# Will this change to a Trainium2 kernel pass its check?

The kernel runs 3 model parts in a row (glmedge, zamba, falcon3) on the 8 cores of one Trainium2 chip. It is written with Tile and Bass and kept as a source tree under src/, which a build step joins into one file. The check builds it, runs it in the instruction-level simulator with the race detector on, and compares the outputs with a reference. The source before the change passes.

## The change

~~~diff
--- a/src/falcon3/setup.py
+++ b/src/falcon3/setup.py
@@ -13,8 +13,9 @@
     for q in range(4):
         quarter = slice(32 * q, 32 * q + 32)
         pool.tensor_copy(t("fold")[quarter, :], t("ident")[quarter, quarter])
-    pool.memset(t("pay3")[:], 0.0)
+    for name in ("pay3", "qall", "y3g", "land"):
+        pool.memset(t(name)[:], 0.0)
 def zeros(k):
-    for name in ("qbd", "pbd", "qall", "y3g", "land"):
-        k.pool.memset(k.t(name)[:], 0.0)
+    k.dve.memset(k.t("qbd")[:], 0.0)
+    k.dve.tick(k.dve.memset(k.t("pbd")[:], 0.0))
 
--- a/src/order1.py
+++ b/src/order1.py
@@ -46,13 +46,13 @@
     x.gather(t("x1g1")[:], t("pay1")[:])
     with section(k, "project2") as do:
         do(ffn.stats, 0)
+        do(project.product, 2)
         do(ffn.gate, 0, 0)
-        do(project.product, 2)
+        do(project.pack, 2)
         do(ffn.up, 0, 0)
-        do(project.pack, 2)
         do(taps.spread)
     x.gather(t("x1g2")[:], t("pay2")[:])
-    issue("loads3", [k.stream.hold("pay0"), *load.ffn(k, "gate", 1), *load.ffn(k, "up", 1), *load.down(k)])
+    issue("loads3", [k.stream.hold("pay0"), *load.ffn(k, "gate", 1), k.stream.hold("pay2"), *load.ffn(k, "up", 1), *load.down(k)])
     issue("loads4", [*load2.first(k), *load2.gate(k)])
     with section(k, "ffn01") as do:
         do(ffn.stats, 1)
--- a/src/order2.py
+++ b/src/order2.py
@@ -33,7 +33,8 @@
         do(inproj.narrow, 1)
         do(taps.columns, 0)
         do(steps.rows, 0)
-        do(steps.values, 0)
+        do(steps.scaled, 0)
+        do(steps.skipped, 0)
         do(inproj.values, 1)
         do(steps.widths, 1)
         do(scan.fades, 0, 0)
@@ -52,17 +53,19 @@
         do(gate.turn, 0)
         do(taps.columns, 1)
         do(steps.rows, 1)
-        do(steps.values, 1)
+        do(steps.scaled, 1)
+        do(steps.skipped, 1)
         do(gate.out, 0, 0, 1, 2, 3)
     x.scatter(t("recv0")[:], t("part0")[:])
     x.rows(0, 0, t("res20")[:])
     with section(k, "hand") as do:
+        do(scan.fades, 1, 0)
+        do(scan.links, 1, 0)
         do(inproj.stats, 2)
         do(inproj.narrow, 2)
+        do(setup3.zeros)
         do(inproj.values, 2)
         do(steps.widths, 2)
-        do(scan.fades, 1, 0)
-        do(scan.links, 1, 0)
         do(taps.weigh, 2)
         do(inproj.gate, 2)
         do(gate.leave, 0)
@@ -72,7 +75,6 @@
     x.gather(t("h3g")[:], t("pay3")[:])
     for b in (1, 2):
         x.rows(0, b, t(f"res2{b}")[:])
-    setup3.zeros(k)
     issue("loads7", load3.values(k))
     with section(k, "products3") as do:
         do(scan.mix, 1, 0)
@@ -85,7 +87,8 @@
         do(steps.rows, 2)
         do(scan.fades, 2, 0)
         do(scan.links, 2, 0)
-        do(steps.values, 2)
+        do(steps.scaled, 2)
+        do(steps.skipped, 2)
         do(gate.turn, 1)
         do(qkv3.products)
         do(keys.keys, 1)
--- a/src/zamba/plan.py
+++ b/src/zamba/plan.py
@@ -30,12 +30,12 @@
     a.place("tapped", m.A3 + 7680, [P, c.WIDE])
     a.place("pgT", m.A3 + 9984, [64, 2, 3, P])
     a.place("runT", m.A3 + 11520, [72, 3, P])
-    a.place("vdt", m.A5 + 8192, [P, 3, 8, 64])
     a.place("mT", m.A7, [P, c.OCH, P])
     a.place("step", m.A7 + 1024, [P, 16, 8], F32)
     a.place("dsp", m.A9 + 1024, [P, 3, 24])
     a.place("rsp", m.A9 + 1184, [P, 72])
     a.place("pg", m.A7 + 3072, [P, P])
     for b in range(c.BLOCKS):
+        a.place(f"vdt{b}", m.A5 + 8192 + b * 1024, [P, 8, 64])
         a.place(f"res3{b}", m.A7 + 1536 + b * 512, [P, 256])
 
--- a/src/zamba/scan.py
+++ b/src/zamba/scan.py
@@ -40,7 +40,7 @@
     k.pe.wait(*now.get(f"mask{i}"), *now.get(f"vdt{r}"))
     for h in range(8):
         out = k.acc.f32[:, h * 64 : (h + 1) * 64]
-        mm = k.pe.matmul(out, lhsT=mask[:, h, :], rhs=t("vdt")[:, r, h, :], start=r == h == 0, stop=r == b and h == 7)
+        mm = k.pe.matmul(out, lhsT=mask[:, h, :], rhs=t(f"vdt{r}")[:, h, :], start=r == h == 0, stop=r == b and h == 7)
     full = k.pe.tick(mm)
     now.post(f"mask{i} read", full)
     now.post("acc", full)
--- a/src/zamba/steps.py
+++ b/src/zamba/steps.py
@@ -46,16 +46,20 @@
     ready = k.dve.tick(k.dve.tensor_copy(k.t("runT")[:, b, :], bank.bf[0:72, 0:P]))
     bank.free(ready)
     now.post(f"runT{b}", ready)
-def values(k, b):
+def wide(a):
+    return a.unsqueeze(2).broadcast_to([P, 8, 64])
+def scaled(k, b):
     t, now = k.t, k.now
+    k.dve.wait(*now.get("val"), *now.get("dt"))
     v = t("val")[:].rearrange("p (h e) -> p h e", h=8)
-    wide = lambda a: a.unsqueeze(2).broadcast_to([P, 8, 64])
-    k.dve.wait(*now.get("val"), *now.get("dt"))
-    ready = k.dve.tick(k.dve.tensor_tensor(t("vdt")[:, b, :, :], v, wide(t("step")[:, 4, :]), ALU.mult))
+    ready = k.dve.tick(k.dve.tensor_tensor(t(f"vdt{b}")[:], v, wide(t("step")[:, 4, :]), ALU.mult))
     now.post("vdt ready", ready)
     now.post(f"vdt{b}", ready)
+def skipped(k, b):
+    t, now = k.t, k.now
     k.pool.wait(*now.get("val"), *now.get("vskip read"))
-    skip = k.pool.tick(k.pool.tensor_tensor(t("vskip")[:].rearrange("p (h e) -> p h e", h=8), v, wide(t("skip")[:]), ALU.mult))
+    v, out = (t(name)[:].rearrange("p (h e) -> p h e", h=8) for name in ("val", "vskip"))
+    skip = k.pool.tick(k.pool.tensor_tensor(out, v, wide(t("skip")[:]), ALU.mult))
     now.post("vskip", skip)
-    now.post("val read", ready, skip)
+    now.post("val read", *now.get(f"vdt{b}"), skip)
 
~~~

## Review

The change moves the memsets of qall, y3g and land earlier, splits steps.values, splits vdt into three tiles, adds a hold on pay2, and reorders stages in the sections project2 and hand. Which files does src hold?

~~~text
$ wc -l src/*
    1 src/NAME
  206 src/build.py
   47 src/common/arena.py
   39 src/common/consts.py
   23 src/common/ctx.py
   46 src/common/exchange.py
   51 src/common/lanes.py
    2 src/common/loads.py
   15 src/common/norms.py
   31 src/common/partial.py
   19 src/common/payload.py
   15 src/common/plan.py
   35 src/common/stream.py
    8 src/common/types.py
   77 src/falcon3/attend.py
    7 src/falcon3/config.py
   17 src/falcon3/hand.py
   18 src/falcon3/keys.py
   18 src/falcon3/load.py
   17 src/falcon3/out.py
   42 src/falcon3/plan.py
   60 src/falcon3/qkv.py
   19 src/falcon3/setup.py
   59 src/glmedge/attend.py
    9 src/glmedge/config.py
   20 src/glmedge/down.py
   21 src/glmedge/enter.py
   41 src/glmedge/ffn.py
   29 src/glmedge/load.py
   54 src/glmedge/plan.py
   17 src/glmedge/project.py
   54 src/glmedge/qkv.py
   34 src/main.py
   85 src/order1.py
  135 src/order2.py
   36 src/schedule.py
    9 src/zamba/config.py
   40 src/zamba/gate.py
   39 src/zamba/inproj.py
   22 src/zamba/load.py
   40 src/zamba/plan.py
   46 src/zamba/scan.py
   10 src/zamba/setup.py
   60 src/zamba/steps.py
   51 src/zamba/taps.py
 1724 total
~~~

The listing showed 43 source files beside NAME and build.py, with order2.py of 135 lines as the main place of the change. This look asks in which order order2.py issues sections, exchanges and setup3 before the change.

~~~text
$ cat -n src/order2.py | sed -n '1,80p'
1	from src.common.lanes import section
2	from src.falcon3 import attend as attend3
3	from src.falcon3 import hand, keys
4	from src.falcon3 import load as load3
5	from src.falcon3 import out as out3
6	from src.falcon3 import qkv as qkv3
7	from src.falcon3 import setup as setup3
8	from src.glmedge import down, ffn
9	from src.zamba import gate, inproj, scan, steps, taps
10	from src.zamba import load as load2
11	def layer2(k):
12	    t, x, issue = k.t, k.exchange, k.stream.issue
13	    with section(k, "down2") as do:
14	        do(inproj.stats, 0)
15	        do(inproj.narrow, 0)
16	        do(down.leave, 1)
17	        do(ffn.turn, 2, 1)
18	        do(inproj.values, 0)
19	        do(steps.widths, 0)
20	        do(taps.weigh, 0)
21	        do(down.product, 2, 0)
22	        do(down.pack, 1)
23	        do(down.product, 2, 1, 2, 3)
24	    x.gather(t("x1g1")[:], t("pay1")[:])
25	    x.scatter(t("recv2")[:, :, 0:256], t("part0")[:, :, 0:256])
26	    setup3.constants(k)
27	    issue("loads5", [k.stream.hold("pay1"), k.stream.hold("part0"), *load2.out(k), *load3.constants(k), *load3.products(k), *load3.out(k)])
28	    with section(k, "first") as do:
29	        do(inproj.gate, 0)
30	        do(steps.sums, 0)
31	        do(taps.shift, 0)
32	        do(inproj.stats, 1)
33	        do(inproj.narrow, 1)
34	        do(taps.columns, 0)
35	        do(steps.rows, 0)
36	        do(steps.values, 0)
37	        do(inproj.values, 1)
38	        do(steps.widths, 1)
39	        do(scan.fades, 0, 0)
40	        do(scan.links, 0, 0)
41	        do(down.leave, 2)
42	        do(taps.weigh, 1)
43	        do(inproj.gate, 1)
44	        do(scan.mix, 0, 0)
45	        do(down.pack, 2)
46	    x.gather(t("x1g2")[:], t("pay2")[:])
47	    issue("loads6", [*load3.keys(k, 0), *load3.keys(k, 1)])
48	    with section(k, "ssm0") as do:
49	        do(gate.combine, 0)
50	        do(steps.sums, 1)
51	        do(taps.shift, 1)
52	        do(gate.turn, 0)
53	        do(taps.columns, 1)
54	        do(steps.rows, 1)
55	        do(steps.values, 1)
56	        do(gate.out, 0, 0, 1, 2, 3)
57	    x.scatter(t("recv0")[:], t("part0")[:])
58	    x.rows(0, 0, t("res20")[:])
59	    with section(k, "hand") as do:
60	        do(inproj.stats, 2)
61	        do(inproj.narrow, 2)
62	        do(inproj.values, 2)
63	        do(steps.widths, 2)
64	        do(scan.fades, 1, 0)
65	        do(scan.links, 1, 0)
66	        do(taps.weigh, 2)
67	        do(inproj.gate, 2)
68	        do(gate.leave, 0)
69	        do(steps.sums, 2)
70	        do(taps.shift, 2)
71	        do(hand.hand)
72	    x.gather(t("h3g")[:], t("pay3")[:])
73	    for b in (1, 2):
74	        x.rows(0, b, t(f"res2{b}")[:])
75	    setup3.zeros(k)
76	    issue("loads7", load3.values(k))
77	    with section(k, "products3") as do:
78	        do(scan.mix, 1, 0)
79	        do(scan.fades, 1, 1)
80	        do(scan.links, 1, 1)
~~~

Lines 59 to 75 put setup3.zeros after the h3g gather, outside a section, and the change moves it into the hand section. The diff shows the end of falcon3/setup.py with memsets of pay3, qall, y3g and land on Pool. This look asks what constants does before these memsets.

~~~text
$ cat -n src/falcon3/setup.py | sed -n '1,19p'
1	from concourse import bass
2	from src.common.consts import NEG, select
3	from src.common.types import ALU
4	from src.falcon3 import config as c
5	def constants(k):
6	    t, pool = k.t, k.pool
7	    select(k, t("pick")[:], -1, -2, 1, ALU.is_equal, 0.0, 1.0)
8	    own = t("own")[:].rearrange("p (j i) -> p j i", j=c.TILES)
9	    pool.memset(own, 0.0)
10	    pool.affine_select(own, own, [[-32, c.TILES], [-2, c.EACH]], ALU.is_ge, NEG, base=0, channel_multiplier=1)
11	    pool.affine_select(own, own, [[32, c.TILES], [2, c.EACH]], ALU.is_ge, NEG, base=1, channel_multiplier=-1)
12	    pool.tensor_copy(t("half")[:], t("ident")[0 : c.SEQ, bass.ds(k.pool_id % 2 * c.MINE, c.MINE)])
13	    for q in range(4):
14	        quarter = slice(32 * q, 32 * q + 32)
15	        pool.tensor_copy(t("fold")[quarter, :], t("ident")[quarter, quarter])
16	    pool.memset(t("pay3")[:], 0.0)
17	def zeros(k):
18	    for name in ("qbd", "pbd", "qall", "y3g", "land"):
19	        k.pool.memset(k.t(name)[:], 0.0)
~~~

The memsets of qall, y3g, land, qbd and pbd move to an earlier point. This look asks at which bytes falcon3/plan.py places these tiles.

~~~text
$ cat -n src/falcon3/plan.py | sed -n '1,42p'
1	from src.common import plan as m
2	from src.common.types import F32, P
3	from src.falcon3 import config as c
4	def place(a):
5	    a.place("w3", m.W_3, [P, c.CHUNKS, 512])
6	    a.place("wo3", m.W_O3, [P, c.CHUNKS, 256])
7	    a.place("vc", m.CACHE_V, [P, c.MINE, 2, c.HD])
8	    for i in range(2):
9	        a.place(f"kc{i}", m.CACHE_K + i * 4096, [P, 4, 2, c.HD])
10	        a.place(f"kT{i}", m.KT + i * 8192, [P, 8, 2, c.PAST])
11	    a.place("qbd", m.W_U2, [P, 2, c.TILES, c.STEP * c.EACH])
12	    a.place("pbd", m.W_U2 + 2176, [P, 2, c.TILES, c.STEP * c.EACH])
13	    a.place("q3g", m.G_3, [c.SEQ, 2, 512])
14	    a.place("m3g", m.G_3 + 8192, [P, 8, 64])
15	    a.place("h3g", m.G_3 + 9216, [P, 8, 80])
16	    a.place("y3g", m.G_3 + 10496, [c.SEQ, 8, 256])
17	    a.place("land", m.A4, [P, 8, 256])
18	    o = m.W_Z2
19	    for i in range(2):
20	        a.place(f"turn{i}", o + i * 3072, [c.SEQ, 6, P], F32)
21	    a.place("qr", o + 6656, [c.SEQ, c.G, 2, P])
22	    a.place("kr", o + 7680, [c.SEQ, 2, P])
23	    a.place("p3", o + 8192, [P, 272], F32)
24	    a.place("p3n", o + 9280, [P, 272])
25	    a.place("mix3", o + 9824, [P, c.HD])
26	    a.place("vn", o + 10336, [c.MINE, c.HD])
27	    a.place("q3s", o + 10848, [c.SEQ, 512])
28	    a.place("y3s", o + 11872, [c.SEQ, 256])
29	    a.place("m3s", o + 12384, [P, 64])
30	    a.place("m3c", o + 12512, [P, c.CHUNKS, c.SEQ])
31	    a.place("q3p", o + 13536, [P, 512])
32	    o = m.A8
33	    a.place("qall", o, [P, 2, c.TILES, 32])
34	    a.place("kTn", o + 1376, [P, 2, c.MINE])
35	    a.place("pTn", o + 1440, [c.MINE, P])
36	    a.place("pay3", o + 512, [P, 80])
37	    a.place("pick", o + 672, [P, c.SEQ])
38	    a.place("half", o + 736, [c.SEQ, c.MINE])
39	    a.place("own", o + 768, [P, c.MINE])
40	    a.place("fold", o + 800, [P, c.SEQ])
41	    a.place("cos3", o + 864, [c.SEQ, P])
42	    a.place("sin3", o + 1120, [c.SEQ, P])
~~~

The diff shows zamba tiles in areas named A3, A5, A7 and A9, and the falcon3 plan uses A4 and A8. This look asks where glmedge/plan.py places the tiles of the first layer, which might still live when the memsets now run.

~~~text
$ cat -n src/glmedge/plan.py | sed -n '1,54p'
1	from src.common import plan as m
2	from src.common.types import F32, P
3	from src.glmedge import config as c
4	def place(a):
5	    a.place("wo1", m.W_O1, [P, c.CHUNKS, c.SLICE])
6	    for i, at in enumerate((m.A2, m.A2 + 4096, m.W_D)):
7	        a.place(f"hT{i}", at, [P, c.CHUNKS, P])
8	    for i in range(2):
9	        a.place(f"wqkv{i}", m.W_QKV + i * 8192, [P, c.CHUNKS // 2, c.QKV])
10	        a.place(f"wg{i}", m.W_G + i * 12288, [P, c.CHUNKS, 384])
11	        a.place(f"wu{i}", m.W_U + i * 12288, [P, c.CHUNKS, 384])
12	    for n in range(4):
13	        a.place(f"wd{n}", m.W_D + n * 6144, [P, c.FCH, 512])
14	    for b in range(c.BLOCKS):
15	        a.place(f"in{b}", m.W_U1 + b * 4096, [P, c.D])
16	        a.place(f"recv{b}", m.A1 + b * 4352, [P, 8, 272])
17	        a.place(f"mixg{b}", m.A3 + b * 4096, [P, 8, 2, P])
18	        a.place(f"x1g{b}", m.A4 + b * 4352, [P, 8, 272])
19	        a.place(f"mixs{b}", m.A8 + b * 512, [P, 2, P])
20	        a.place(f"pay{b}", m.A8 + 1536 + b * 544, [P, 272])
21	    for i in range(2):
22	        a.place(f"part{i}", m.A2 + i * 4352, [P, 8, 272])
23	        a.place(f"sil{i}", m.A6 + i * 768, [P, 384])
24	        a.place(f"hid{i}", m.A6 + 1536 + i * 1536, [P, c.FF])
25	        a.place(f"hidT{i}", m.A6 + 4608 + i * 1536, [P, c.FCH, P])
26	    o = m.A5
27	    a.place("qkT", o, [P, 3, 3, P])
28	    a.place("v1", o + 2304, [P, 3, P])
29	    a.place("qkb0", o + 3072, [P, 3, P])
30	    a.place("qkb1", m.W_U1 + 13056, [P, 3, P])
31	    a.place("rot0", m.W_U1 + 12288, [P, 3, 64], F32)
32	    a.place("rot1", o + 3840, [P, 3, 64], F32)
33	    a.place("rot2", o + 4608, [P, 3, 32, 2], F32)
34	    for i, at in enumerate((o + 5376, m.A6)):
35	        a.place(f"prob{i}", at, [P, 2, 384], F32)
36	        a.place(f"probn{i}", at + 3072, [P, 2, 384])
37	        a.place(f"probT{i}", at + 4608, [P, 2, 3, P])
38	    a.place("x_sl", m.A7, [P, 3, c.SLICE])
39	    for b in range(c.BLOCKS):
40	        a.place(f"res1{b}", m.A7 + 1536 + b * 1024, [P, c.SLICE], F32)
41	        a.place(f"res2{b}", m.A7 + 4608 + b * 512, [P, c.SLICE])
42	    s = m.A8 + 3168
43	    for i, name in enumerate([f"r{n}{b}" for n in range(1, 5) for b in range(3)] + ["soft0", "soft1", "ss4", "r5", "soft3"]):
44	        a.place(name, s + 32 * i, [P, 8], F32)
45	    a.place("gains", s + 544, [P, 32], F32)
46	    for i in range(2):
47	        a.place(f"xb{i}", s + 672 + i * 512, [P, c.SLICE])
48	    a.place("tree", m.CACHE_K, [P, 4, 256], F32)
49	    a.place("graw", s + 2720, [32, P])
50	    a.place("cos1", s + 2976, [P, 3, 32])
51	    a.place("sin1", s + 3168, [P, 3, 32])
52	    a.place("cos2", m.A9 + 1024, [P, 3, 64])
53	    a.place("junk", m.A9, [P, 512])
54	    a.place("wide", m.A4 + 8704, [P, c.D])
~~~

qbd stands at W_U2 and pbd at W_U2 + 2176, and x1g0 and land stand at A4. This look asks which engines of inproj.py read x1g0, in stats, narrow, values and gate.

~~~text
$ cat -n src/zamba/inproj.py | sed -n '1,39p'
1	from src.common import norms
2	from src.common.types import ACTF, ALU, P
3	from src.zamba import config as c
4	def stats(k, b):
5	    r = k.t(f"r3{b}")[:, 0:1]
6	    k.now.post(f"r3{b}", norms.gathered(k, r, k.t(f"x1g{b}")[:, :, 256:258], c.D, c.EPS))
7	def product(k, b, name, n):
8	    x, w, bank = k.t(f"x1g{b}"), k.t(name), k.mm.hold(k.pe)
9	    for ch in range(c.CHUNKS):
10	        j = ch % 2 * P
11	        mm = k.pe.matmul(bank.f32[:, 0:n], lhsT=x[:, ch // 2, j : j + P], rhs=w[:, ch, :], start=ch == 0, stop=ch == c.CHUNKS - 1)
12	    full = k.pe.tick(mm)
13	    k.last(name, full)
14	    k.last(f"x1g{b}", full, *k.now.get(f"r3{b}"))
15	    return bank, full
16	def narrow(k, b):
17	    t, now, r = k.t, k.now, k.t(f"r3{b}")[:, 0:1]
18	    bank, full = product(k, b, "ws2", 136)
19	    k.dve.wait(full, *now.get(f"r3{b}"), *now.get("step read"))
20	    ready = k.dve.tick(k.dve.scalar_tensor_tensor(t("step")[:, 0, :], bank.f32[:, 128:136], r, t("dtb")[:], ALU.mult, ALU.add))
21	    now.post("step", ready)
22	    k.act.wait(ready, *now.get(f"u{b % 2} read"))
23	    ready = k.act.tick(k.act.activation(t(f"u{b % 2}")[:, c.VAL : c.WIDE], bank.f32[:, 0:128], ACTF.Copy, scale=r))
24	    bank.free(ready)
25	    now.post(f"u{b % 2} narrow", ready)
26	def values(k, b):
27	    bank, full = product(k, b, "wv2", c.VAL)
28	    k.act.wait(full, *k.now.get(f"r3{b}"), *k.now.get(f"u{b % 2} read"))
29	    r = k.t(f"r3{b}")[:, 0:1]
30	    ready = k.act.tick(k.act.activation(k.t(f"u{b % 2}")[:, 0 : c.VAL], bank.f32, ACTF.Copy, scale=r))
31	    bank.free(ready)
32	    k.now.post(f"u{b % 2} wide", ready)
33	def gate(k, b):
34	    bank, full = product(k, b, "wz2", c.VAL)
35	    k.act.wait(full, *k.now.get(f"r3{b}"), *k.now.get(f"sz{b % 2} read"))
36	    r = k.t(f"r3{b}")[:, 0:1]
37	    ready = k.act.tick(k.act.activation(k.t(f"sz{b % 2}")[:], bank.f32, ACTF.Silu, scale=r))
38	    bank.free(ready)
39	    k.now.post(f"sz{b % 2}", ready)
~~~

The plans place tiles at bases such as A4, A8, G_3 and W_U2. This look asks what numbers common/plan.py gives these bases, to tell which tiles overlap.

~~~text
$ cat -n src/common/plan.py | sed -n '1,15p'
1	W_QKV, W_O1, W_G, W_U, W_D, W_U1, W_U2 = 0, 16384, 24576, 49152, 73728, 98304, 114688
2	W_Z2, W_O2, W_3, KT = W_QKV, W_G, W_G + 16384, W_G + 32768
3	CACHE_V, CACHE_K, W_O3 = W_U1, W_O1, W_D + 16384
4	G_3 = W_D
5	CONST = 119296
6	A1 = CONST + 12288
7	A2 = A1 + 13056
8	A3 = A2 + 8704
9	A4 = A3 + 13056
10	A5 = A4 + 13056
11	A6 = A5 + 11520
12	A7 = A6 + 7680
13	A8 = A7 + 6144
14	A9 = A8 + 6528
15	END = 212_800
~~~

The matmul at inproj.py line 11 reads x1g0 in gate, which order2.py line 29 runs after setup3.constants; land starts at A4 with x1g0. Other hazards are y3g over wd1, the vdt splits and the pay2 hold. Does lib track which tensor last wrote bytes?

~~~text
$ grep -rnE 'stale|uninit|unwritten|another tensor|different tensor|clobber|overwritten' lib/concourse
(library or docs, not printed)
~~~

The plans give the bytes of x1g0, wd1, qbd, pbd, qall, y3g and land, and the diff those of vdt. This look asks which lines in src read or write these tiles and ws2, and in which files.

~~~text
$ grep -rnE 'x1g|"land"|"y3g"|"qall"|"qbd"|"pbd"|ws2|vdt|"wd|wd\{|mixs|taps4' src
src/order2.py:24:    x.gather(t("x1g1")[:], t("pay1")[:])
src/order2.py:46:    x.gather(t("x1g2")[:], t("pay2")[:])
src/order2.py:129:    x.to_root(t("y3g")[:], t("y3s")[:])
src/order2.py:131:    k.sp.dma_start(out=k.outs[2].rearrange("i (r f) -> i r f", r=8), in_=t("y3g")[:])
src/order2.py:134:    x.to_root(t("land")[:], t("res32")[:])
src/order2.py:135:    k.sp.dma_start(out=k.outs[1][256:384, :].rearrange("p (r f) -> p r f", r=8), in_=t("land")[:])
src/schedule.py:35:    buffers = [t(f"{name}{b}")[:] for name in ("mixg", "x1g", "recv") for b in BLOCKS] + [t(n)[:] for n in ("h3g", "q3g", "m3g", "y3g", "land")]
src/common/exchange.py:19:        mixg, mixs = self.k.t(f"mixg{b}")[:], self.k.t(f"mixs{b}")[:]
src/common/exchange.py:20:        self.gather(mixg.rearrange("p r h t -> p r (h t)"), mixs.rearrange("p h t -> p (h t)"))
src/order1.py:41:    x.gather(t("x1g0")[:], t("pay0")[:])
src/order1.py:46:    x.gather(t("x1g1")[:], t("pay1")[:])
src/order1.py:54:    x.gather(t("x1g2")[:], t("pay2")[:])
src/order1.py:83:    x.gather(t("x1g0")[:], t("pay0")[:])
src/zamba/inproj.py:6:    k.now.post(f"r3{b}", norms.gathered(k, r, k.t(f"x1g{b}")[:, :, 256:258], c.D, c.EPS))
src/zamba/inproj.py:8:    x, w, bank = k.t(f"x1g{b}"), k.t(name), k.mm.hold(k.pe)
src/zamba/inproj.py:14:    k.last(f"x1g{b}", full, *k.now.get(f"r3{b}"))
src/zamba/inproj.py:18:    bank, full = product(k, b, "ws2", 136)
src/zamba/plan.py:6:    a.place("ws2", m.W_U2, [P, c.CHUNKS, 136])
src/zamba/plan.py:12:    a.place("taps4", m.W_D + 16384, [c.TAPS, c.WIDE])
src/zamba/plan.py:33:    a.place("vdt", m.A5 + 8192, [P, 3, 8, 64])
src/zamba/steps.py:14:    k.dve.wait(*now.get("step"), *now.get("vdt ready"))
src/zamba/steps.py:54:    ready = k.dve.tick(k.dve.tensor_tensor(t("vdt")[:, b, :, :], v, wide(t("step")[:, 4, :]), ALU.mult))
src/zamba/steps.py:55:    now.post("vdt ready", ready)
src/zamba/steps.py:56:    now.post(f"vdt{b}", ready)
src/zamba/taps.py:8:            full = k.pe.tick(k.pe.matmul(bank.f32[:, 0:n], lhsT=row, rhs=k.t("taps4")[:, cols], start=True, stop=True))
src/zamba/load.py:6:    taps, rw = t("taps4"), t("rows")
src/zamba/load.py:8:        yield "taps4", taps[:, first : first + n], i["zamba_taps"][:, bass.ds(offset + base, n)]
src/zamba/load.py:14:    yield "ws2", t("ws2")[:, :, 0:64], rows(u[:, bass.ds(pid // 2 * 64 + 4096, 64)])
src/zamba/load.py:15:    yield "ws2", t("ws2")[:, :, 64:128], rows(u[:, bass.ds(pid // 2 * 64 + 4352, 64)])
src/zamba/load.py:16:    yield "ws2", t("ws2")[:, :, 128:136], rows(i["zamba_w_dt"])
src/zamba/scan.py:40:    k.pe.wait(*now.get(f"mask{i}"), *now.get(f"vdt{r}"))
src/zamba/scan.py:43:        mm = k.pe.matmul(out, lhsT=mask[:, h, :], rhs=t("vdt")[:, r, h, :], start=r == h == 0, stop=r == b and h == 7)
src/glmedge/down.py:7:    full, ends = partial.product(k, f"part{i}", k.t(f"hidT{i}"), "wd", c.FCH, quarters, *ready)
src/glmedge/plan.py:13:        a.place(f"wd{n}", m.W_D + n * 6144, [P, c.FCH, 512])
src/glmedge/plan.py:18:        a.place(f"x1g{b}", m.A4 + b * 4352, [P, 8, 272])
src/glmedge/plan.py:19:        a.place(f"mixs{b}", m.A8 + b * 512, [P, 2, P])
src/glmedge/ffn.py:6:    k.now.post(f"r2{b}", norms.gathered(k, r, k.t(f"x1g{b}")[:, :, 256:258], c.D, c.EPS))
src/glmedge/ffn.py:21:    k.last(f"x1g{b}", full, *now.get(f"r2{b}"))
src/glmedge/ffn.py:23:    x, w, bank = k.t(f"x1g{b}"), k.t(name), k.mm.hold(k.pe)
src/glmedge/attend.py:57:    ready = k.act.tick(k.act.copy(t(f"mixs{b}")[:], mixed))
(54 lines in all)
~~~

order1.py line 83 fills x1g0 before down2, and no later gather of x1g0 stands before order2.py line 29. ws2 stands at W_U2 under qbd and pbd. This look asks which lines of the simulator stub bass_interp_rust.pyi speak of shadow memory and of reads it refuses.

~~~text
$ grep -rnE '[Ss]hadow|uninit|overlap|tensor.*read|unwritten' lib/concourse/bass_interp_rust.pyi
(library or docs, not printed)
~~~

Lines 446 to 465 of lib/concourse/bass_interp_rust.pyi hold a check that refuses unwritten or foreign bytes by default. This look asks what a write records there and whether the check is on by default.

~~~text
$ cat -n lib/concourse/bass_interp_rust.pyi | sed -n '440,490p'
(library or docs, not printed)
~~~

y3g at W_D + 10496 overlaps wd1 at W_D + 6144 and wd2 at W_D + 12288, and glmedge/down.py line 7 passes wd to partial.product. This look asks which mark partial.py leaves on the wd tiles.

~~~text
$ cat -n src/common/partial.py | sed -n '1,31p'
1	from src.common.types import ALU
2	def product(k, name, xT, weight, chunks, quarters, *marks):
3	    out, ends = k.t(name), []
4	    for n in quarters:
5	        bank = k.mm.hold(k.pe)
6	        k.pe.wait(*marks)
7	        w = k.t(f"{weight}{n}")
8	        for ch in range(chunks):
9	            mm = k.pe.matmul(bank.f32, lhsT=xT[:, ch, :], rhs=w[:, ch, :], start=ch == 0, stop=ch == chunks - 1)
10	        full = k.pe.tick(mm)
11	        lane = (k.dve, k.act)[n % 2]
12	        lane.wait(full)
13	        copy = lane.copy if n % 2 else lane.tensor_copy
14	        ends.append(lane.tick(copy(out[:, 2 * n : 2 * n + 2, 0:256], bank.f32.rearrange("p (s f) -> p s f", s=2))))
15	        bank.free(ends[-1])
16	        k.last(f"{weight}{n}", full)
17	    return full, ends
18	def total_dve(k, received):
19	    tree = k.t("tree")
20	    src, n = received[:, :, 0:256], 4
21	    marks = k.now.get("tree read")
22	    while n:
23	        k.dve.wait(*marks)
24	        marks = (k.dve.tick(k.dve.tensor_tensor(tree[:, 0:n, :], src[:, 0:n, :], src[:, n : 2 * n, :], ALU.add)),)
25	        src, n = tree, n // 2
26	    return tree[:, 0, :], marks[0]
27	def total_pe(k, received):
28	    bank = k.mm.hold(k.pe)
29	    for r in range(8):
30	        mm = k.pe.matmul(bank.f32[:, 0:256], lhsT=k.t("ident")[:], rhs=received[:, r, 0:256], start=r == 0, stop=r == 7)
31	    return bank, k.pe.tick(mm)
~~~

The stub lines showed that, by default, reading unwritten bytes or bytes that a different tensor wrote last raises an error, and partial.py line 16 marks the wd tiles at their last matmul. Open: whether any other hazard fires before the read of x1g0. The run of the check on the changed kernel is to answer which outcome comes.

## Verdict

1. The change moves the memset of land from after the hand section (order2.py line 75) into setup3.constants, called at order2.py line 26, before the section first.
2. land lies at A4 with 8 * 256 * 2 = 4096 bytes; x1g0 lies at A4 + 0 * 4352 (falcon3/plan.py line 17, glmedge/plan.py line 18). They share those bytes.
3. x1g0 is gathered at order1.py line 83, and the grep shows no later gather. inproj.gate 0 at order2.py line 29 runs inproj.product, whose PE matmul reads x1g0 (inproj.py lines 8 and 11). The old place came after that read.
4. By default the simulator's shadow memory refuses a read of bytes that a different tensor wrote last. The matmul on x1g0 is likely refused.
5. qbd and pbd over ws2: narrow 2 makes DVE wait for its PE mark (inproj.py line 19) before the memsets. Closed for ws2.
6. y3g over wd1 and wd2: their last products stand in down2 and partial.py line 16 marks them. Closed for wd.
7. vdt0 to vdt2 end at A5 + 8192 + 3 * 1024 = A5 + 11264, below A6 = A5 + 11520; the vdt marks are posted in scaled. Closed.
8. Open: the pay2 hold, the project2 order, the size of qall, and the untick'd qbd memset. These weigh less.

Forecast: bad read.

## The check

~~~text
tile_stack_glmedge_zamba_falcon3.py: 43 modules, 1570 lines
E   concourse.bass_interp.WorkerFailure: Worker process crashed during simulation: 1 (exit code 1), 2 (exit code 1), 3 (exit code 1), 4 (exit code 1), 5 (exit code 1), 6 (exit code 1), 7 (exit code 1), 8 (exit code 1)
E   Worker 1 raised RuntimeError: Attempt to read data for sbuf tensor timed_kernel/x1g0_126 (id: 39) accessed memory that's potentially conflicting with
E     - timed_kernel/land_251 (debug: Some(OpDebugInfo(OpDebugInfoData { op_name: None, tensorizer_id: None, filename: Some("tile_stack_glmedge_zamba_falcon3.py"), lineno: Some(30), bass_funcname: Some("common_arena__Arena.place"), kernel_name: Some("test_tile_stack_glmedge_zamba_falcon3:timed_kernel"), 
E    [len(self.mem_ids) = 187]
E   caused by RuntimeError: in instruction I-1534: OpDebugInfo(OpDebugInfoData { op_name: None, tensorizer_id: None, filename: Some("tile_stack_glmedge_zamba_falcon3.py"), lineno: Some(1064), bass_funcname: Some("zamba_inproj__product"), kernel_name: Some("test_tile_stack_glmedge_zamba_falcon3:timed_kernel"), 
E   (The other workers' errors are in this exception's `raised`, and on stderr.)
1 failed
~~~

## Finding the cause

The run gave a read of x1g0 in zamba_inproj__product that conflicts with land, a bad read. This look asks which lines of check.log name tensors in conflict, beyond x1g0 and land.

~~~text
$ grep -rnE 'accessed memory|potentially conflicting|SemaphoreRace|RaceCondition|Waiting|WARN' check.log
33:RuntimeError: Attempt to read data for sbuf tensor timed_kernel/x1g0_126 (id: 39) accessed memory that's potentially conflicting with
53:RuntimeError: Attempt to read data for sbuf tensor timed_kernel/x1g0_126 (id: 39) accessed memory that's potentially conflicting with
73:RuntimeError: Attempt to read data for sbuf tensor timed_kernel/x1g0_126 (id: 39) accessed memory that's potentially conflicting with
93:RuntimeError: Attempt to read data for sbuf tensor timed_kernel/x1g0_126 (id: 39) accessed memory that's potentially conflicting with
113:RuntimeError: Attempt to read data for sbuf tensor timed_kernel/x1g0_126 (id: 39) accessed memory that's potentially conflicting with
133:RuntimeError: Attempt to read data for sbuf tensor timed_kernel/x1g0_126 (id: 39) accessed memory that's potentially conflicting with
153:RuntimeError: Attempt to read data for sbuf tensor timed_kernel/x1g0_126 (id: 39) accessed memory that's potentially conflicting with
173:RuntimeError: Attempt to read data for sbuf tensor timed_kernel/x1g0_126 (id: 39) accessed memory that's potentially conflicting with
190:E   Worker 1 raised RuntimeError: Attempt to read data for sbuf tensor timed_kernel/x1g0_126 (id: 39) accessed memory that's potentially conflicting with
~~~

Each of these lines names x1g0_126 as the tensor read; land_251 is named in the check's output above. This look asks which lines of falcon3 use qbd, pbd, qall, y3g and land.

~~~text
$ grep -rnE 'qbd|pbd|qall|y3g|land|TILES|STEP|EACH' src/falcon3
src/falcon3/config.py:4:TILES, EACH = 4, 4
src/falcon3/config.py:7:STEP = 32 + G
src/falcon3/setup.py:8:    own = t("own")[:].rearrange("p (j i) -> p j i", j=c.TILES)
src/falcon3/setup.py:10:    pool.affine_select(own, own, [[-32, c.TILES], [-2, c.EACH]], ALU.is_ge, NEG, base=0, channel_multiplier=1)
src/falcon3/setup.py:11:    pool.affine_select(own, own, [[32, c.TILES], [2, c.EACH]], ALU.is_ge, NEG, base=1, channel_multiplier=-1)
src/falcon3/setup.py:16:    for name in ("pay3", "qall", "y3g", "land"):
src/falcon3/setup.py:19:    k.dve.memset(k.t("qbd")[:], 0.0)
src/falcon3/setup.py:20:    k.dve.tick(k.dve.memset(k.t("pbd")[:], 0.0))
src/falcon3/plan.py:11:    a.place("qbd", m.W_U2, [P, 2, c.TILES, c.STEP * c.EACH])
src/falcon3/plan.py:12:    a.place("pbd", m.W_U2 + 2176, [P, 2, c.TILES, c.STEP * c.EACH])
src/falcon3/plan.py:16:    a.place("y3g", m.G_3 + 10496, [c.SEQ, 8, 256])
src/falcon3/plan.py:17:    a.place("land", m.A4, [P, 8, 256])
src/falcon3/plan.py:33:    a.place("qall", o, [P, 2, c.TILES, 32])
src/falcon3/attend.py:5:    for i in range(c.EACH):
src/falcon3/attend.py:7:            for j in range(c.TILES):
src/falcon3/attend.py:8:                stop = not more and i == c.EACH - 1 and n == 1
src/falcon3/attend.py:17:    qbd = t("qbd")
src/falcon3/attend.py:19:    tiles(k, bank, c.PAST, lambda j, i, n: window(qbd, j, i, n), lambda b, n: kT[b // 8][:, b % 8, n, :], True)
src/falcon3/attend.py:20:    for j in range(c.TILES):
src/falcon3/attend.py:23:            k.pe.matmul(new, lhsT=t("qall")[:, n, j, :], rhs=t("kTn")[:, n, :], start=False, stop=False, tile_position=(0, 32 * j))
src/falcon3/attend.py:46:    diag = t("pbd")[:].rearrange("p n j (i s) -> p n j i s", s=c.STEP)
src/falcon3/attend.py:49:        cols = bank.bf[:, n * P : (n + 1) * P].rearrange("p (j m) -> p j m", j=c.TILES)
src/falcon3/attend.py:57:    pbd, vc = t("pbd"), t("vc")
src/falcon3/attend.py:58:    tiles(k, bank, c.HD, lambda j, i, n: window(pbd, j, i, n), lambda b, n: vc[:, b, n, :], True)
src/falcon3/attend.py:59:    for j in range(c.TILES):
src/falcon3/attend.py:72:    out = t("m3s")[:].rearrange("p (g e j i) -> p g e j i", g=2, e=2, j=c.TILES)
src/falcon3/attend.py:73:    cols = bank.bf[:, 0 : 2 * P].rearrange("p (e j m) -> p e j m", e=2, j=c.TILES)
src/falcon3/qkv.py:8:        half, j = ch % 2 * c.SEQ, 32 * (ch % c.TILES)
src/falcon3/qkv.py:51:    diag = t("qbd")[:].rearrange("p e j (i s) -> p e j i s", s=c.STEP)
src/falcon3/qkv.py:53:        src = q[:, e].rearrange("p g (j i) -> p j i g", i=c.EACH)
src/falcon3/qkv.py:55:        ready = k.dve.tick(k.dve.tensor_copy(t("qall")[:, e, :, 0:8].rearrange("p j (i g) -> p j i g", g=2), src))
~~~

The change calls setup3.zeros inside the hand section and setup3.constants before first. This look asks how the changed order2.py places them against inproj.gate 0, the last reader of x1g0.

~~~text
$ cat -n src/order2.py | sed -n '24,84p'
24	    x.gather(t("x1g1")[:], t("pay1")[:])
25	    x.scatter(t("recv2")[:, :, 0:256], t("part0")[:, :, 0:256])
26	    setup3.constants(k)
27	    issue("loads5", [k.stream.hold("pay1"), k.stream.hold("part0"), *load2.out(k), *load3.constants(k), *load3.products(k), *load3.out(k)])
28	    with section(k, "first") as do:
29	        do(inproj.gate, 0)
30	        do(steps.sums, 0)
31	        do(taps.shift, 0)
32	        do(inproj.stats, 1)
33	        do(inproj.narrow, 1)
34	        do(taps.columns, 0)
35	        do(steps.rows, 0)
36	        do(steps.scaled, 0)
37	        do(steps.skipped, 0)
38	        do(inproj.values, 1)
39	        do(steps.widths, 1)
40	        do(scan.fades, 0, 0)
41	        do(scan.links, 0, 0)
42	        do(down.leave, 2)
43	        do(taps.weigh, 1)
44	        do(inproj.gate, 1)
45	        do(scan.mix, 0, 0)
46	        do(down.pack, 2)
47	    x.gather(t("x1g2")[:], t("pay2")[:])
48	    issue("loads6", [*load3.keys(k, 0), *load3.keys(k, 1)])
49	    with section(k, "ssm0") as do:
50	        do(gate.combine, 0)
51	        do(steps.sums, 1)
52	        do(taps.shift, 1)
53	        do(gate.turn, 0)
54	        do(taps.columns, 1)
55	        do(steps.rows, 1)
56	        do(steps.scaled, 1)
57	        do(steps.skipped, 1)
58	        do(gate.out, 0, 0, 1, 2, 3)
59	    x.scatter(t("recv0")[:], t("part0")[:])
60	    x.rows(0, 0, t("res20")[:])
61	    with section(k, "hand") as do:
62	        do(scan.fades, 1, 0)
63	        do(scan.links, 1, 0)
64	        do(inproj.stats, 2)
65	        do(inproj.narrow, 2)
66	        do(setup3.zeros)
67	        do(inproj.values, 2)
68	        do(steps.widths, 2)
69	        do(taps.weigh, 2)
70	        do(inproj.gate, 2)
71	        do(gate.leave, 0)
72	        do(steps.sums, 2)
73	        do(taps.shift, 2)
74	        do(hand.hand)
75	    x.gather(t("h3g")[:], t("pay3")[:])
76	    for b in (1, 2):
77	        x.rows(0, b, t(f"res2{b}")[:])
78	    issue("loads7", load3.values(k))
79	    with section(k, "products3") as do:
80	        do(scan.mix, 1, 0)
81	        do(scan.fades, 1, 1)
82	        do(scan.links, 1, 1)
83	        do(keys.keys, 0)
84	        do(scan.mix, 1, 1)
~~~

The diff changed both functions of falcon3/setup.py, and the message names land. This look asks how the changed constants and zeros read now.

~~~text
$ cat -n src/falcon3/setup.py | sed -n '1,25p'
1	from concourse import bass
2	from src.common.consts import NEG, select
3	from src.common.types import ALU
4	from src.falcon3 import config as c
5	def constants(k):
6	    t, pool = k.t, k.pool
7	    select(k, t("pick")[:], -1, -2, 1, ALU.is_equal, 0.0, 1.0)
8	    own = t("own")[:].rearrange("p (j i) -> p j i", j=c.TILES)
9	    pool.memset(own, 0.0)
10	    pool.affine_select(own, own, [[-32, c.TILES], [-2, c.EACH]], ALU.is_ge, NEG, base=0, channel_multiplier=1)
11	    pool.affine_select(own, own, [[32, c.TILES], [2, c.EACH]], ALU.is_ge, NEG, base=1, channel_multiplier=-1)
12	    pool.tensor_copy(t("half")[:], t("ident")[0 : c.SEQ, bass.ds(k.pool_id % 2 * c.MINE, c.MINE)])
13	    for q in range(4):
14	        quarter = slice(32 * q, 32 * q + 32)
15	        pool.tensor_copy(t("fold")[quarter, :], t("ident")[quarter, quarter])
16	    for name in ("pay3", "qall", "y3g", "land"):
17	        pool.memset(t(name)[:], 0.0)
18	def zeros(k):
19	    k.dve.memset(k.t("qbd")[:], 0.0)
20	    k.dve.tick(k.dve.memset(k.t("pbd")[:], 0.0))
~~~

The changed files showed land cleared in constants at order2.py line 26, before inproj.gate 0 at line 29, and check.log names x1g0 in each message of the grep. This run is to answer whether the kernel passes when land is cleared after the section first.

The message says that a read of x1g0 in zamba_inproj__product met bytes last written through land. falcon3/plan.py line 17 places land at A4 and glmedge/plan.py line 18 places x1g0 there too. falcon3/setup.py lines 16 and 17 clear land on Pool inside constants, which order2.py line 26 calls. inproj.gate 0 at order2.py line 29 comes later and its PE matmul reads x1g0 through inproj.py lines 8 and 11. Tile orders the two accesses as aliases in this program order, so the zeros come before the read. The line of the change that set it off is the tuple with land in constants; before the change, land was cleared after the section hand. Clearing land after the section first puts it behind the gate of block 0.

~~~diff
--- a/src/falcon3/setup.py
+++ b/src/falcon3/setup.py
@@ -13,7 +13,7 @@
     for q in range(4):
         quarter = slice(32 * q, 32 * q + 32)
         pool.tensor_copy(t("fold")[quarter, :], t("ident")[quarter, quarter])
-    for name in ("pay3", "qall", "y3g", "land"):
+    for name in ("pay3", "qall", "y3g"):
         pool.memset(t(name)[:], 0.0)
 def zeros(k):
     k.dve.memset(k.t("qbd")[:], 0.0)
--- a/src/order2.py
+++ b/src/order2.py
@@ -45,6 +45,7 @@
         do(scan.mix, 0, 0)
         do(down.pack, 2)
     x.gather(t("x1g2")[:], t("pay2")[:])
+    k.pool.memset(t("land")[:], 0.0)
     issue("loads6", [*load3.keys(k, 0), *load3.keys(k, 1)])
     with section(k, "ssm0") as do:
         do(gate.combine, 0)
~~~

The check likely passes: land is cleared after inproj.gate 0 has read x1g0, Tile orders the alias at the edge of the section first, and qall, y3g, qbd and pbd keep their new places. A further fault elsewhere in the change remains possible but less likely.

~~~text
tile_stack_glmedge_zamba_falcon3.py: 43 modules, 1571 lines
Relative error of output 0 in the simulator: 4.263e-03
Relative error of output 1 in the simulator: 6.478e-03
Relative error of output 2 in the simulator: 7.307e-03
1 passed
~~~

The fix was run again with one part left out at a time (lines of the changed kernel):
- src/falcon3/setup.py:16: needed; without it: E   concourse.bass_interp.WorkerFailure: Worker process crashed during simulation: 1 (exit code 1), 2 (exit code 1), 3 (exit code 1), 4 (exit code 1), 5 (exit code 1), 6 (exit code 1), 7 (exit code 1)
- src/order2.py:48: needed; without it: E   concourse.bass_interp.WorkerFailure: Worker process crashed during simulation: 2 (exit code 1), 4 (exit code 1), 5 (exit code 1), 6 (exit code 1), 7 (exit code 1)

## Why

src/falcon3/setup.py cleared land in setup3.constants, which src/order2.py calls before the section first. land and x1g0 both start at A4. In first, inproj.gate 0 still reads x1g0 through product in src/zamba/inproj.py, and no gather refills x1g0 in between. The run stopped at a read of x1g0 in zamba_inproj__product and named land as potentially conflicting.

With the clear moved behind first, the check passed. Putting land back into the early loop while keeping the later clear crashed the run again, so the early clear suffices to fail it. Dropping only the later clear also crashed the run; neither of these two lines names a tensor.

Clearing land before inproj.gate 0 read x1g0 failed; clearing it after that read, behind hand in the original source or behind first in the repaired one, held.

Read before the verdict: src/order2.py:1-80, src/falcon3/setup.py:1-19, src/falcon3/plan.py:1-42, src/glmedge/plan.py:1-54, src/zamba/inproj.py:1-39, src/common/plan.py:1-15, lib/concourse/bass_interp_rust.pyi:440-490, src/common/partial.py:1-31.
